# Will this change to a Trainium2 kernel pass its check?

The kernel runs 4 model parts in a row (lintf, samvit, mingru, tinystar) on the 8 cores of one Trainium2 chip. It is written with Tile and Bass and kept as a source tree under src/, which a build step joins into one file. The check builds it, runs it in the instruction-level simulator with the race detector on, and compares the outputs with a reference. The source before the change passes.

## The change

~~~diff
--- a/src/common/exchange.py
+++ b/src/common/exchange.py
@@ -5,7 +5,7 @@
 POOL = mybir.EngineType.Pool
 BUFFERS = {
     "state": ("lin_parts",),
-    "kv": ("sam_k", "sam_v"),
+    "window": ("sam_other",),
     "hidden_in": ("sam_hh",),
     "sums": ("sam_recv",),
     "normed": ("min_h",),
--- a/src/common/project.py
+++ b/src/common/project.py
@@ -1,11 +1,11 @@
 from src.common import mm, vectors
 from src.common.arena import bank
 from src.common.kit import P
-def project(k, s, b, w, x, kts, mts, n, bias, residual=None, ready=None, late=False):
-    out = bank(k, b, [P, mts, n])
-    mms = [vectors.bias_mm(k, out[:, m, :], bias, m, n) for m in range(mts)]
-    rest = [(out[:, m, :], *residual(m)) for m in range(mts)] if residual else []
-    product = list(mm.features(lambda m: out[:, m, :], w, x, range(kts), range(mts), ready))
+def project(k, s, b, w, x, kts, mts, n, bias, residual=None, ready=None, late=False, first=0):
+    out, ms = bank(k, b, [P, mts, n]), range(first, first + mts)
+    mms = [vectors.bias_mm(k, out[:, m - first, :], bias, m, n) for m in ms]
+    rest = [(out[:, m - first, :], *residual(m)) for m in ms] if residual else []
+    product = list(mm.features(lambda m: out[:, m - first, :], w, x, range(kts), ms, ready))
     return out, mm.chain(s.pe, mms + (product + rest if late else rest + product))
 def split_sum(k, s, tag, out, b, after):
     m = s.act.copy(k.t[f"{tag}_x2b"][:], out, after=after)
--- a/src/samvit/attention.py
+++ b/src/samvit/attention.py
@@ -9,7 +9,7 @@
     at = slice(PER * g, PER * g + PER)
     out = bank(k, plan.S[g], [P, PER, P])
     mms = [(out[:, i, :], k.t["sam_rev"][:], pb[:, PER * g + i]) for i in range(PER)]
-    mms += [(out[:, i, :], q[:, PER * g + i, :], keys[:, :, PER * g + i, :]) for i in range(PER)]
+    mms += [(out[:, i, :], q[:, PER * g + i, :], keys[:, PER * g + i, :]) for i in range(PER)]
     m = mm.chain(s.pe, mms)
     m = s.dve.tensor_reduce(mx[:, at], out, X, OP.max, negate=True, after=[m])
     for i in range(PER):
--- a/src/samvit/loads.py
+++ b/src/samvit/loads.py
@@ -1,6 +1,6 @@
 from src.common.stream import cols, rows
 def loads(ins):
-    for w in "kvq":
+    for w in "qkv":
         yield [("sam_w" + w, cols(ins["samvit_w_" + w]))]
     yield [("sam_wo", cols(ins["samvit_w_o"]))]
     for i in range(2):
--- a/src/samvit/plan.py
+++ b/src/samvit/plan.py
@@ -3,8 +3,7 @@
     ("const", "sam_rev", [P, P], BF),
     ("odd", "sam_pb", [P, 6, 2, 64], BF),
     ("odd", "sam_h", [P, 6, 64], BF),
-    ("recv", "sam_k", [P, 2, 6, 64], BF),
-    ("recv", "sam_v", [P, 768], BF),
+    ("recv", "sam_other", [P, 6, 64], BF),
     ("odd", "sam_q", [P, 6, P], BF),
     ("odd", "sam_mx", [P, 6], F32),
     ("odd", "sam_p", [P, 6, P], BF),
@@ -16,22 +15,25 @@
     ("odd", "sam_send", [P, 6, 64], BF, "sam_mix"),
     ("odd", "sam_x2", [P, 6, 64], F32),
     ("odd", "sam_a_c", [P, 4, 64], F32, "sam_x2"),
+    ("odd", "sam_all", [P, 6, P], BF, "sam_x2"),
     ("odd", "sam_x2b", [P, 6, 64], BF),
     ("odd", "sam_a_sq", [P, 4, 64], BF, "sam_x2b"),
     ("odd", "sam_sq", [P, 6, 64], BF),
+    ("odd", "sam_y", [P, 6, 64], BF),
+    ("odd", "sam_v", [P, 768], BF, "sam_sq"),
     ("odd", "sam_c", [P, 6, 64], F32),
     ("odd", "sam_a_t", [P, 6, 64], F32, "sam_c"),
     ("odd", "sam_own", [P, 6, 64], F32, "sam_c"),
+    ("odd", "sam_k", [P, 6, P], BF, "sam_c"),
     ("odd", "sam_rstd", [P, 64], F32),
     ("odd", "sam_a_rstd", [P, 64], F32, "sam_rstd"),
-    ("odd", "min_xt", [P, 4, 320], BF, "sam_x2"),
+    ("odd", "min_xt", [P, 4, 320], BF, "sam_p"),
     ("recv", "sam_hh", [P, 2, 6, 64], BF),
     ("recv", "sam_recv", [P, 6, 64], BF),
-    ("odd", "sam_y", [P, 6, 64], BF),
     ("odd", "sam_rows", [64, 768], BF, "sam_q"),
-    ("odd", "lin_rows0", [64, 512], BF, "sam_pt"),
+    ("odd", "lin_rows0", [64, 512], BF, "sam_rinv"),
 ]
-NORM_A, K, V, Q = (4, 5), 6, (7, 4), 5
+NORM_A, Q, K, V = (4, 5), 5, (6, 7), (4, 3)
 S, PT, DEN, MIX = (6, 7), (4, 5), 0, 1
 OUT, NORM_M = 2, (3, 0)
 MLP, ROWS = (4, 5, 6, 7, 1), 2
--- a/src/samvit/project_in.py
+++ b/src/samvit/project_in.py
@@ -5,21 +5,26 @@
 from src.samvit.config import EPS, FOLD, KT, N, SCALE, WIDTH
 def normed(k, s):
     y, h = k.t["lin_y1"], k.t["sam_h"]
-    norm.feature_norm(k, s, "sam_a", y[:], y[:], h, FOLD, WIDTH, EPS, "samvit_g_a", "samvit_b_a", plan.NORM_A, (None, None), idle=(3, 5, plan.K))
+    norm.feature_norm(k, s, "sam_a", y[:], y[:], h, FOLD, WIDTH, EPS, "samvit_g_a", "samvit_b_a", plan.NORM_A, (None, None), idle=(3, 5, plan.Q))
     s.holds(y, h, *(k.t["sam_a_" + n] for n in ("sq", "c", "t", "rstd")), k.t["ones"], k.t[EPS], k.t["cols_samvit"])
+def own_half(k, s):
+    s.pool.tensor_copy(k.t["sam_all"][:, :, 0:N], k.t["sam_h"][:])
+    s.holds(k.t["sam_h"], k.t["sam_all"])
 def keys_values(k, s):
-    h, k_all, v_all, wv = k.t["sam_h"], k.t["sam_k"], k.t["sam_v"], k.w["sam_wv"]
-    out, m = project.project(k, s, plan.K, mm.column_blocks([k.w["sam_wk"]], KT), lambda kt: h[:, kt, :], KT, KT, N, "samvit_b_k")
-    s.act.copy(k_all[:, 0], out, after=[m], last=[k.banks[plan.K]])
-    marks = []
+    h, keys, v, wv = k.t["sam_all"], k.t["sam_k"], k.t["sam_v"], k.w["sam_wv"]
+    ready = s.dve.tensor_copy(h[:, :, N:P], k.t["sam_other"][:])
+    for g in range(2):
+        at = slice(3 * g, 3 * g + 3)
+        w = mm.column_blocks([k.w["sam_wk"]], KT)
+        out, m = project.project(k, s, plan.K[g], w, lambda kt: h[:, kt, :], KT, 3, P, "samvit_b_k", ready=lambda kt: [ready], first=3 * g)
+        s.act.copy(keys[:, at, :], out, after=[m], last=[k.banks[plan.K[g]]])
     for g in range(2):
         b, at = plan.V[g], slice(g * 384, g * 384 + 384)
-        out = bank(k, b, [N, 384])
-        mms = [vectors.bias_row_mm(k, out[:, c * P : (c + 1) * P], "samvit_b_v", 3 * g + c, N) for c in range(3)]
+        out = bank(k, b, [P, 384])
+        mms = [vectors.bias_row_mm(k, out[:, c * P : (c + 1) * P], "samvit_b_v", 3 * g + c, P) for c in range(3)]
         m = mm.chain(s.pe, mms + [(out, h[:, kt, :], wv[:, kt, at]) for kt in range(KT)])
-        marks.append((s.dve.tensor_copy, s.act.copy)[g](v_all[0:N, at], out, after=[m]))
-    s.holds(h, k_all, v_all, k.t["ident"], k.t["vec_samvit"], k.slot_of["sam_wk"], k.slot_of["sam_wv"], *(k.banks[b] for b in plan.V))
-    return marks
+        (s.dve.tensor_copy, s.act.copy)[g](v[:, at], out, after=[m], last=[k.banks[b]])
+    s.holds(h, keys, v, k.t["sam_other"], k.t["ident"], k.t["vec_samvit"], k.slot_of["sam_wk"], k.slot_of["sam_wv"])
 def queries(k, s):
     h, q = k.t["sam_h"], k.t["sam_q"]
     out, m = project.project(k, s, plan.Q, mm.column_blocks([k.w["sam_wq"]], KT), lambda kt: h[:, kt, :], KT, KT, N, "samvit_b_q")
--- a/src/schedule.py
+++ b/src/schedule.py
@@ -87,17 +87,18 @@
 def samvit(k, take):
     with section(k, "sam_norm") as s:
         project_in.normed(k, s)
-    with section(k, "sam_kv") as s:
-        project_in.keys_values(k, s)
-    exchange.pair_swap(k, "kv", [(k.t["sam_k"][:, 1], k.t["sam_k"][:, 0]), (k.t["sam_v"][64:128, :], k.t["sam_v"][0:64, :])])
+    exchange.pair_swap(k, "window", [(k.t["sam_other"][:], k.t["sam_h"][:])])
     take(4)
     with section(k, "sam_q") as s:
+        project_in.own_half(k, s)
         project_in.queries(k, s)
         rows.to_rows(k, s, k.t["lin_y1"], k.t["lin_rows1"][:], lin_plan.REST[1]["rows"])
         s.holds(k.t["lin_rows1"], k.t["lin_y1"])
     outputs.send(k, "y0", 1)
     vectors.load(k, "tinystar", k.pool)
     first_half_mixed(k)
+    with section(k, "sam_kv") as s:
+        project_in.keys_values(k, s)
     with section(k, "sam_attention") as s:
         sam_second.attend(k, s, sam_attention.run(k, s))
     exchange.pair_swap(k, "hidden_in", [(k.t["sam_hh"][:, 1], k.t["sam_hh"][:, 0])])
~~~

## Review

The diff places several tiles of src/samvit/plan.py over others: the new sam_all over sam_x2, sam_v over sam_sq, sam_k over sam_c, min_xt over sam_p, lin_rows0 over sam_rinv. What are the shapes, the kinds and the alias fields of these tiles and their hosts, where present, in the table before the change, and which banks stand beside NORM_A, K, V and Q?

~~~text
$ cat -n src/samvit/plan.py | sed -n '1,60p'
1	from src.common.kit import BF, F32, P
2	TENSORS = [
3	    ("const", "sam_rev", [P, P], BF),
4	    ("odd", "sam_pb", [P, 6, 2, 64], BF),
5	    ("odd", "sam_h", [P, 6, 64], BF),
6	    ("recv", "sam_k", [P, 2, 6, 64], BF),
7	    ("recv", "sam_v", [P, 768], BF),
8	    ("odd", "sam_q", [P, 6, P], BF),
9	    ("odd", "sam_mx", [P, 6], F32),
10	    ("odd", "sam_p", [P, 6, P], BF),
11	    ("odd", "sam_pt", [P, 6, P], BF),
12	    ("odd", "sam_hid", [P, 12, P], BF, "sam_p"),
13	    ("odd", "sam_rinv", [P, 6, 64], F32),
14	    ("odd", "sam_t", [P, 6, 64], F32, "sam_rinv"),
15	    ("odd", "sam_mix", [P, 6, 64], BF),
16	    ("odd", "sam_send", [P, 6, 64], BF, "sam_mix"),
17	    ("odd", "sam_x2", [P, 6, 64], F32),
18	    ("odd", "sam_a_c", [P, 4, 64], F32, "sam_x2"),
19	    ("odd", "sam_x2b", [P, 6, 64], BF),
20	    ("odd", "sam_a_sq", [P, 4, 64], BF, "sam_x2b"),
21	    ("odd", "sam_sq", [P, 6, 64], BF),
22	    ("odd", "sam_c", [P, 6, 64], F32),
23	    ("odd", "sam_a_t", [P, 6, 64], F32, "sam_c"),
24	    ("odd", "sam_own", [P, 6, 64], F32, "sam_c"),
25	    ("odd", "sam_rstd", [P, 64], F32),
26	    ("odd", "sam_a_rstd", [P, 64], F32, "sam_rstd"),
27	    ("odd", "min_xt", [P, 4, 320], BF, "sam_x2"),
28	    ("recv", "sam_hh", [P, 2, 6, 64], BF),
29	    ("recv", "sam_recv", [P, 6, 64], BF),
30	    ("odd", "sam_y", [P, 6, 64], BF),
31	    ("odd", "sam_rows", [64, 768], BF, "sam_q"),
32	    ("odd", "lin_rows0", [64, 512], BF, "sam_pt"),
33	]
34	NORM_A, K, V, Q = (4, 5), 6, (7, 4), 5
35	S, PT, DEN, MIX = (6, 7), (4, 5), 0, 1
36	OUT, NORM_M = 2, (3, 0)
37	MLP, ROWS = (4, 5, 6, 7, 1), 2
~~~

src/samvit/plan.py answers it: sam_x2, sam_rinv and sam_c take 1536 bytes a partition, sam_sq and sam_y 768 each, and min_xt takes 2560, more than sam_p alone. From the diff's hunk in src/schedule.py: in what order do the sections around samvit run, and where is lin_rows0 filled?

~~~text
$ cat -n src/schedule.py | sed -n '40,119p'
40	        groups[16:16] = [tin_loads.past(ins, "k"), tin_loads.past(ins, "v")]
41	        take = Stream(k, groups, ORDER).take
42	        pid = setup.first(k, take)
43	        take(3)
44	        sam_bias.load(k, k.sp, pid)
45	        setup.zeros(k)
46	        lintf(k, take)
47	        samvit(k, take)
48	        mingru(k, take)
49	        tinystar(k, take)
50	def lintf(k, take):
51	    with section(k, "lin_in") as s:
52	        state.run(k, s, norm_in.run(k, s, norm_in.stats(k, s)))
53	    exchange.all_gather(k, "state", k.t["lin_parts"][:], k.t["lin_part"][:].rearrange(FLAT), "R p c -> S p R c")
54	    take(6, sent="lin_part")
55	    vectors.load(k, "samvit", k.pool)
56	    vectors.load(k, "mingru", k.pool)
57	    with section(k, "lin_q") as s:
58	        query.run(k, s)
59	    with section(k, "cols_lintf") as s:
60	        vectors.columns(k, s, "lintf", 2)
61	    with section(k, "lin_attend1") as s:
62	        x2 = lin_second.output(k, s, 1, mix.mixed(k, s, 1, mix.state(k, s)))
63	        ready = lin_second.normed(k, s, 1, *x2)
64	        tables.use(k, "gelu")
65	        ring = Ring(*lin_plan.REST[1]["ring"])
66	        lin_second.down(k, s, ring, 1, x2[0], lin_second.up(k, s, ring, ready))
67	    tables.use(k, "ln_exp")
68	    with section(k, "cols_samvit") as s:
69	        vectors.columns(k, s, "samvit", 3)
70	def first_half_mixed(k):
71	    with section(k, "lin_mixed0") as s:
72	        mix.mixed(k, s, 0)
73	def first_half_output(k):
74	    with section(k, "lin_output0") as s:
75	        lin_second.output(k, s, 0, None)
76	def first_half_norm(k):
77	    with section(k, "lin_norm0") as s:
78	        lin_second.normed(k, s, 0, None, None)
79	def first_half_mlp(k):
80	    with section(k, "lin_mlp0") as s:
81	        ring = Ring(*lin_plan.REST[0]["ring"])
82	        marks = lin_second.up(k, s, ring)
83	        tables.use(k, "ln_exp")
84	        m = lin_second.down(k, s, ring, 0, None, marks)
85	        rows.to_rows(k, s, k.t["lin_y0"], k.t["lin_rows0"][:], lin_plan.REST[0]["rows"], [m])
86	        s.holds(k.t["lin_rows0"])
87	def samvit(k, take):
88	    with section(k, "sam_norm") as s:
89	        project_in.normed(k, s)
90	    with section(k, "sam_kv") as s:
91	        project_in.keys_values(k, s)
92	    exchange.pair_swap(k, "kv", [(k.t["sam_k"][:, 1], k.t["sam_k"][:, 0]), (k.t["sam_v"][64:128, :], k.t["sam_v"][0:64, :])])
93	    take(4)
94	    with section(k, "sam_q") as s:
95	        project_in.queries(k, s)
96	        rows.to_rows(k, s, k.t["lin_y1"], k.t["lin_rows1"][:], lin_plan.REST[1]["rows"])
97	        s.holds(k.t["lin_rows1"], k.t["lin_y1"])
98	    outputs.send(k, "y0", 1)
99	    vectors.load(k, "tinystar", k.pool)
100	    first_half_mixed(k)
101	    with section(k, "sam_attention") as s:
102	        sam_second.attend(k, s, sam_attention.run(k, s))
103	    exchange.pair_swap(k, "hidden_in", [(k.t["sam_hh"][:, 1], k.t["sam_hh"][:, 0])])
104	    take(6)
105	    first_half_output(k)
106	    tables.use(k, "gelu")
107	    with section(k, "sam_mlp") as s:
108	        sam_second.mlp(k, s)
109	    exchange.pair_swap(k, "sums", [(k.t["sam_recv"][:], k.t["sam_send"][:])])
110	    with section(k, "tin_pair_keys") as s:
111	        tin_keys.pair_keys(k, s)
112	    tables.use(k, "ln_exp")
113	    with section(k, "min_cols") as s:
114	        vectors.columns(k, s, "mingru", 0)
115	    with section(k, "min_gain") as s:
116	        stats.fold_gain(k, s)
117	def mingru(k, take):
118	    with section(k, "sam_finish") as s:
119	        stats.normed(k, s, sam_second.finish(k, s, 4))
~~~

src/schedule.py places the swap before take(4) at line 93, and first_half_mixed at line 100 will now run before keys_values; min_xt's filling is not shown, and lin_rows0 is filled at line 85. From the BUFFERS hunk: how does pair_swap in src/common/exchange.py order the send after sam_h is written, and the reader of sam_other after arrival?

~~~text
$ cat -n src/common/exchange.py | sed -n '1,80p'
1	from contextlib import contextmanager
2	from concourse import mybir
3	from concourse.replica_groups import get_hbm_peer
4	from src.common.plan import GROUPS
5	POOL = mybir.EngineType.Pool
6	BUFFERS = {
7	    "state": ("lin_parts",),
8	    "kv": ("sam_k", "sam_v"),
9	    "hidden_in": ("sam_hh",),
10	    "sums": ("sam_recv",),
11	    "normed": ("min_h",),
12	    "x": ("min_x",),
13	    "z": ("min_z",),
14	    "step": ("tin_hh",),
15	    "step_sums": ("tin_parts",),
16	    "y3": ("tin_rows",),
17	}
18	@contextmanager
19	def opened(k, gathers):
20	    outs = [k.t[n][:] for names in BUFFERS.values() for n in names] + [g[:, :] for g in gathers.values()]
21	    names = [*BUFFERS, *gathers]
22	    with k.tc.collective(replica_groups=GROUPS, sems=len(names), shared_outs=outs) as cc:
23	        k.cc, k.cc_sem = cc, dict(zip(names, cc.sems))
24	        yield
25	def all_gather(k, name, dst, src, pattern):
26	    inc = k.cc.remote_dma_broadcast_einops(dst, src, remote_sem=k.cc_sem[name], repeat=pattern)
27	    k.cc.wait_inc(k.cc_sem[name], inc, acquire=[dst])
28	def all_to_all(k, name, dst, src, pattern):
29	    inc = k.cc.remote_dma_broadcast_einops(dst, src, remote_sem=k.cc_sem[name], rearrange=pattern)
30	    k.cc.wait_inc(k.cc_sem[name], inc, acquire=[dst])
31	def pair_swap(k, name, moves):
32	    sem = k.cc_sem[name]
33	    for arm in k.tc.SwitchCoreId([POOL], n=128):
34	        to = get_hbm_peer(arm.pa)
35	        for dst, src in moves:
36	            k.cc.remote_dma(dst, src, remote_sem=sem, pid=to.peer_pid, routing_id=to.peer_routing_id, dma_engine_mask=to.peer_dma_mask)
37	    k.cc.wait_inc(sem, 16 * len(moves), acquire=[dst for dst, _ in moves])
~~~

src/common/exchange.py answers it: pair_swap sends under SwitchCoreId, then wait_inc acquires sam_other after 16 times one move; ordering after sam_h's writers rests on Tile. Open hazards: alias overlap of sam_all, sam_v, sam_k, min_xt and lin_rows0, bank reuse by K and V, narrow bias operands, lost waits. Which lines of src/ name these tiles or their hosts?

~~~text
$ grep -rnE 'sam_(k|v|x2b?|sq|y|rinv|t|p|pt|hid|rows)"|min_xt|lin_rows0|sam_c"|f"\{tag\}_|f"\{n(ame)?\}_' src
src/outputs.py:6:    return {name: k.nc.dram_tensor(f"{name}_all", list(shape), BF) for name, shape in SHAPES.items()}
src/outputs.py:11:        return [(lambda r: r * 64, k.t["sam_rows"][:])]
src/samvit/project_in.py:11:    h, k_all, v_all, wv = k.t["sam_h"], k.t["sam_k"], k.t["sam_v"], k.w["sam_wv"]
src/samvit/plan.py:6:    ("recv", "sam_k", [P, 2, 6, 64], BF),
src/samvit/plan.py:7:    ("recv", "sam_v", [P, 768], BF),
src/samvit/plan.py:10:    ("odd", "sam_p", [P, 6, P], BF),
src/samvit/plan.py:11:    ("odd", "sam_pt", [P, 6, P], BF),
src/samvit/plan.py:12:    ("odd", "sam_hid", [P, 12, P], BF, "sam_p"),
src/samvit/plan.py:13:    ("odd", "sam_rinv", [P, 6, 64], F32),
src/samvit/plan.py:14:    ("odd", "sam_t", [P, 6, 64], F32, "sam_rinv"),
src/samvit/plan.py:17:    ("odd", "sam_x2", [P, 6, 64], F32),
src/samvit/plan.py:18:    ("odd", "sam_a_c", [P, 4, 64], F32, "sam_x2"),
src/samvit/plan.py:19:    ("odd", "sam_x2b", [P, 6, 64], BF),
src/samvit/plan.py:20:    ("odd", "sam_a_sq", [P, 4, 64], BF, "sam_x2b"),
src/samvit/plan.py:21:    ("odd", "sam_sq", [P, 6, 64], BF),
src/samvit/plan.py:22:    ("odd", "sam_c", [P, 6, 64], F32),
src/samvit/plan.py:23:    ("odd", "sam_a_t", [P, 6, 64], F32, "sam_c"),
src/samvit/plan.py:24:    ("odd", "sam_own", [P, 6, 64], F32, "sam_c"),
src/samvit/plan.py:27:    ("odd", "min_xt", [P, 4, 320], BF, "sam_x2"),
src/samvit/plan.py:30:    ("odd", "sam_y", [P, 6, 64], BF),
src/samvit/plan.py:31:    ("odd", "sam_rows", [64, 768], BF, "sam_q"),
src/samvit/plan.py:32:    ("odd", "lin_rows0", [64, 512], BF, "sam_pt"),
src/samvit/attention.py:20:    p, pt = k.t["sam_p"], k.t["sam_pt"]
src/samvit/attention.py:26:    pt, v, rinv, mix = k.t["sam_pt"], k.t["sam_v"], k.t["sam_rinv"], k.t["sam_mix"]
src/samvit/second.py:7:    y, mix, x2, x2b, hh = (k.t[n] for n in ("lin_y1", "sam_mix", "sam_x2", "sam_x2b", "sam_hh"))
src/samvit/second.py:29:    y, own, recv = k.t["sam_y"], k.t["sam_own"], k.t["sam_recv"]
src/schedule.py:85:        rows.to_rows(k, s, k.t["lin_y0"], k.t["lin_rows0"][:], lin_plan.REST[0]["rows"], [m])
src/schedule.py:86:        s.holds(k.t["lin_rows0"])
src/schedule.py:92:    exchange.pair_swap(k, "kv", [(k.t["sam_k"][:, 1], k.t["sam_k"][:, 0]), (k.t["sam_v"][64:128, :], k.t["sam_v"][0:64, :])])
src/schedule.py:121:    exchange.all_gather(k, "x", k.t["min_x"][:], k.t["sam_y"][:, 0:4, :].rearrange(FLAT), "R p c -> S p R c")
src/schedule.py:125:    with section(k, "sam_rows") as s:
src/schedule.py:126:        rows.to_rows(k, s, k.t["sam_y"], k.t["sam_rows"][:], sam_plan.ROWS)
src/schedule.py:127:        s.holds(k.t["sam_y"], k.t["sam_rows"], k.t["ident"])
src/common/norm.py:19:    sq, t, rstd = k.t[f"{tag}_sq"], k.t[f"{tag}_t"], k.t[f"{tag}_rstd"]
src/common/norm.py:24:        src = k.t[f"{tag}_c"][:]
src/common/project.py:11:    m = s.act.copy(k.t[f"{tag}_x2b"][:], out, after=after)
src/common/project.py:12:    return m, s.dve.tensor_copy(k.t[f"{tag}_x2"][:], out, after=[m], last=[k.banks[b]])
src/common/exchange.py:8:    "kv": ("sam_k", "sam_v"),
src/mingru/stats.py:13:    x, sq, rs, sh = k.t["sam_y"][:, 0:KT, :], k.t["min_ssq"], k.t["min_srs"], k.t["min_sh"]
src/mingru/stats.py:19:    s.holds(k.t["sam_y"], sq, rs, sh, k.t["ones"], k.t[EPS])
(41 lines in all)
~~~

src/common/exchange.py shows one wait per swap and leaves order to Tile. Where are section, holds, bank, the placement kinds odd and recv, and the bias helpers defined?

~~~text
$ grep -rnE 'def (section|holds|bank|chain|features|bias_mm|bias_row_mm|to_rows|feature_norm|column_blocks|place|tensors|open|allocate)\b|"odd"|"recv"|class |idle' src/common
src/common/mm.py:1:def chain(pe, mms, after=(), last=()):
src/common/mm.py:9:def idle(k, s, n, b, after=()):
src/common/mm.py:22:def features(out, w, x, kts, mts, ready=None):
src/common/mm.py:26:def column_blocks(w, per):
src/common/norm.py:16:def feature_norm(k, s, tag, x, xb, h, kts, width, eps, gain, shift, banks, after, idle=(0, 0, 0)):
src/common/norm.py:26:        mm.idle(k, s, idle[0], banks[1])
src/common/norm.py:31:    mm.idle(k, s, idle[1], idle[2])
src/common/section.py:3:class Lane:
src/common/section.py:24:class Section:
src/common/section.py:29:    def holds(self, *tensors):
src/common/section.py:36:def section(k, name):
src/common/kit.py:8:class Kit:
src/common/arena.py:3:PRIVATE = ("const", "recv", "keys")
src/common/arena.py:4:SHARED = ("even", "odd")
src/common/arena.py:48:def bank(k, i, shape, dtype=F32, base=0):
src/common/stream.py:21:class Stream:
src/common/rows.py:4:def to_rows(k, s, y, rows, b, after=(), copy=None):
src/common/vectors.py:34:def bias_mm(k, out, name, chunk, n):
src/common/vectors.py:37:def bias_row_mm(k, out, name, chunk, m):
src/common/ring.py:1:class Ring:
~~~

The greps list mm.idle called at src/common/norm.py lines 26 and 31, and the arena's bank at src/common/arena.py line 48. The diff passes idle=(3, 5, plan.Q), so bank 5, while NORM_A is (4, 5). From that: in src/common/norm.py, which statistic lies in banks[1] when line 31 idles into idle[2], and when is it read?

~~~text
$ cat -n src/common/norm.py | sed -n '1,60p'
1	from src.common import mm, vectors
2	from src.common.arena import bank
3	from src.common.kit import ACT, OP, P
4	def spread(ap, n, m):
5	    return ap.unsqueeze(1).broadcast_to([P, n, m])
6	def inverse_root(k, s, out, var, scale, eps, after, last=()):
7	    m = s.act.activation(out, var, ACT.Ln, bias=k.t[eps][:], scale=scale, after=after, last=last)
8	    return s.act.activation(out, out, ACT.Exp, scale=-0.5, after=[m])
9	def reciprocal(k, s, out, in_, eps, after, last=()):
10	    m = s.act.activation(out, in_, ACT.Ln, bias=k.t[eps][:] if eps else 0.0, after=after, last=last)
11	    return s.act.activation(out, out, ACT.Exp, scale=-1.0, after=[m])
12	def affine(s, who, out, in_, g, b, after):
13	    if who == "act":
14	        return s.act.activation(out, in_, ACT.Identity, bias=b, scale=g, after=after)
15	    return s.dve.tensor_scalar(out, in_, g, b, OP.mult, OP.add, after=after)
16	def feature_norm(k, s, tag, x, xb, h, kts, width, eps, gain, shift, banks, after, idle=(0, 0, 0)):
17	    _, nd, n = x.shape
18	    nk = len(kts)
19	    sq, t, rstd = k.t[f"{tag}_sq"], k.t[f"{tag}_t"], k.t[f"{tag}_rstd"]
20	    src, m = x, after[0]
21	    if shift is not None:
22	        tot = bank(k, banks[0], [P, n])
23	        m = mm.chain(s.pe, ((tot, k.t["ones"][:], xb[:, kt, :]) for kt in kts), after=[after[1]])
24	        src = k.t[f"{tag}_c"][:]
25	        m = s.dve.scalar_tensor_tensor(src, spread(tot, nd, n), -1.0 / width, x, OP.mult, OP.add, after=[m, after[0]], last=[k.banks[banks[0]]])
26	        mm.idle(k, s, idle[0], banks[1])
27	    centred = m
28	    m = s.act.activation(sq[:], src, ACT.Square, after=[m])
29	    var = bank(k, banks[1], [P, n])
30	    m = mm.chain(s.pe, ((var, k.t["ones"][:], sq[:, kt, :]) for kt in kts), after=[m], last=[sq])
31	    mm.idle(k, s, idle[1], idle[2])
32	    for lo, hi in ((0, nd), (nd, nk)):
33	        if hi > lo:
34	            g = s.dve.tensor_tensor(t[:, lo:hi, :], src[:, kts[lo] : kts[lo] + hi - lo, :], vectors.spread(k, gain, lo, hi, n), OP.mult, after=[centred])
35	    m = inverse_root(k, s, rstd[:], var, 1.0 / width, eps, [m], last=[k.banks[banks[1]]])
36	    out = h if shift is None else t
37	    m = s.dve.tensor_tensor(out[:, 0:nk, :], t[:, 0:nk, :], spread(rstd[:], nk, n), OP.mult, after=[m, g])
38	    if shift is not None:
39	        m = s.dve.tensor_tensor(h[:, 0:nk, :], t[:, 0:nk, :], vectors.spread(k, shift, 0, nk, n), OP.add, after=[m])
40	    return [m] * nk
~~~

src/common/norm.py calls mm.idle(k, s, idle[1], idle[2]), a function the second grep placed at src/common/mm.py line 9. Which bytes of the named bank do its matmuls write, with what start flag, which operands do they read, and in what order do they stand on the engine behind other chains?

~~~text
$ cat -n src/common/mm.py | sed -n '1,40p'
1	def chain(pe, mms, after=(), last=()):
2	    mms = list(mms)
3	    pe.wait(*after)
4	    for i, (out, lhsT, rhs, *marks) in enumerate(mms):
5	        if marks:
6	            pe.wait(*marks[0])
7	        inst = pe.engine.matmul(out, lhsT, rhs, start=i == 0, stop=i == len(mms) - 1)
8	    return pe.count(inst, last)
9	def idle(k, s, n, b, after=()):
10	    s.pe.wait(*after)
11	    ones, out = k.t["ones"], k.banks[b]
12	    for i in range(n):
13	        inst = s.pe.engine.matmul(out[:, :], ones[:], ones[:, 0:1].broadcast_to([128, 512]), start=True, stop=True)
14	    if n:
15	        s.pe.count(inst, [out])
16	        s.holds(ones)
17	def transposes(pe, pairs, ident, after=(), last=()):
18	    pe.wait(*after)
19	    for out, in_ in pairs:
20	        inst = pe.engine.transpose(out, in_, ident)
21	    return pe.count(inst, last)
22	def features(out, w, x, kts, mts, ready=None):
23	    for kt in kts:
24	        for i, m in enumerate(mts):
25	            yield (out(m), w(kt, m), x(kt), ready(kt)) if ready and i == 0 else (out(m), w(kt, m), x(kt))
26	def column_blocks(w, per):
27	    return lambda kt, m: w[m // per][:, kt, m % per * 128 : (m % per + 1) * 128]
28	def row_blocks(w, per):
29	    return lambda kt, m: w[kt // per][:, kt % per, m * 128 : (m + 1) * 128]
~~~

src/common/section.py defines Lane at line 3 and Section at line 24 by the grep. Whether a bank or tile reuse within one section or between sections is ordered depends on it: what do after and last turn into?

~~~text
$ cat -n src/common/section.py | sed -n '1,60p'
1	from contextlib import contextmanager
2	NAMES = ("pe", "act", "dve", "pool")
3	class Lane:
4	    def __init__(self, name, engine, sem, done):
5	        self.engine, self.sem, self.done, self.n, self.passed = engine, sem, done, 0, {}
6	        self.serial = name == "pool"
7	    def wait(self, *marks):
8	        for lane, n in filter(None, marks):
9	            if self.passed.get(id(lane), 0) < n:
10	                self.engine.wait_ge(lane.sem, n)
11	                self.passed[id(lane)] = n
12	    def count(self, inst, last=()):
13	        inst.then_inc(self.sem, 1)
14	        self.n += 1
15	        if last:
16	            self.done.setdefault((self.sem, self.n), []).extend(t[:] for t in last)
17	        return self, self.n
18	    def __getattr__(self, name):
19	        call = getattr(self.engine, name)
20	        def counted(*args, after=(), last=(), **kw):
21	            self.wait(*after, (self, self.n) if self.serial else None)
22	            return self.count(call(*args, **kw), last)
23	        return counted
24	class Section:
25	    def __init__(self, k):
26	        self.done, self.held = {}, []
27	        self.lanes = [Lane(n, getattr(k, n), k.sems[n], self.done) for n in NAMES]
28	        self.pe, self.act, self.dve, self.pool = self.lanes
29	    def holds(self, *tensors):
30	        self.held += [t[:] for t in tensors]
31	    def close(self):
32	        for lane in self.lanes:
33	            if lane.n:
34	                self.done.setdefault((lane.sem, lane.n), []).extend(self.held)
35	@contextmanager
36	def section(k, name):
37	    s = Section(k)
38	    with k.tc.tile_critical(name=name, done=s.done):
39	        yield s
40	        s.close()
~~~

The grep placed PRIVATE and SHARED kinds at src/common/arena.py lines 3 and 4 and bank at line 48. How does the arena place a tile that names a host, is an overlap that runs past the host's end refused, and is a bank one Tile tensor or a fresh view?

~~~text
$ cat -n src/common/arena.py | sed -n '1,70p'
1	from contextlib import contextmanager
2	from src.common.kit import BF, F32, P
3	PRIVATE = ("const", "recv", "keys")
4	SHARED = ("even", "odd")
5	SLOT = 4608
6	def size_of(shape, dtype):
7	    n = 4 if dtype == F32 else 2
8	    for s in shape[1:]:
9	        n *= s
10	    return (n + 31) // 32 * 32
11	def layout(plans, slots):
12	    end = {r: 0 for r in PRIVATE + SHARED}
13	    spots = {}
14	    for plan in plans:
15	        at = {r: end[r] if r in PRIVATE else 0 for r in end}
16	        for region, name, shape, dtype, *over in plan:
17	            assert name not in spots, name
18	            if over:
19	                spots[name] = spots[over[0]]
20	                continue
21	            spots[name] = (region, at[region])
22	            at[region] += size_of(shape, dtype)
23	        for r in end:
24	            end[r] = max(end[r], at[r])
25	    base, total = {}, slots * SLOT * 2
26	    for r in PRIVATE + SHARED:
27	        base[r], total = total, total + end[r]
28	    return {name: base[region] + at for name, (region, at) in spots.items()}, total
29	def check_apart(plans, spots, apart):
30	    size = {name: size_of(shape, dtype) for plan in plans for _, name, shape, dtype, *_ in plan}
31	    for ones, others in apart:
32	        for a in ones:
33	            for b in others:
34	                assert spots[a] + size[a] <= spots[b] or spots[b] + size[b] <= spots[a], (a, b)
35	@contextmanager
36	def placed(k, plans, slots, apart=()):
37	    nc = k.nc
38	    spots, total = layout(plans, slots)
39	    check_apart(plans, spots, apart)
40	    with nc.sbuf_tensor("arena", [P, total // 2], BF) as arena:
41	        base = nc.lookup_mloc(arena).addr
42	        for plan in plans:
43	            for _, name, shape, dtype, *_ in plan:
44	                k.t[name] = nc.alloc_sbuf_tensor_at(name, list(shape), dtype, offset=base + spots[name])
45	        k.slots = [nc.alloc_sbuf_tensor_at(f"slot{i}", [P, SLOT], BF, offset=base + i * SLOT * 2) for i in range(slots)]
46	        k.banks = [nc.alloc_psum_tensor(f"bank{i}", [P, 512], F32) for i in range(8)]
47	        yield
48	def bank(k, i, shape, dtype=F32, base=0):
49	    n = 1
50	    for s in shape[1:]:
51	        n *= s
52	    ap = k.banks[i][:, :]
53	    if dtype == BF:
54	        ap = ap.bitcast(BF)
55	    ap = ap[base : base + shape[0], 0:n]
56	    if len(shape) == 3:
57	        ap = ap.rearrange("p (a b) -> p a b", a=shape[1])
58	    return ap
~~~

src/common/norm.py answers: line 29 puts var in banks[1], bank 5, line 35 reads it on act after line 30 alone; src/common/mm.py line 13 writes the whole idle bank, now 5. src/common/arena.py: hosts share offsets and apart pairs are asserted. The q-k-v load order remains open: how does src/common/stream.py assign slots, and can take(4) before keys_values reach a held slot?

~~~text
$ cat -n src/common/stream.py | sed -n '1,60p'
1	from math import prod
2	from src.common.arena import SLOT
3	from src.common.kit import P
4	RUN = 512
5	SEMS = 4
6	PATTERNS = {1: ("p (a) -> p a",), 2: ("p (a b) -> p a b",), 3: ("p (a b c) -> p a b c",)}
7	def whole(src, *shape):
8	    return [(lambda v: v, src)], shape
9	def strips(src, *shape):
10	    n = shape[-1]
11	    return [(lambda v, c=c: v[:, :, c : min(c + RUN, n)], src[:, :, c : min(c + RUN, n)]) for c in range(0, n, RUN)], shape
12	def cols(w, lo=0, hi=None):
13	    hi = w.shape[1] if hi is None else hi
14	    return strips(w[:, lo:hi].rearrange("(k p) n -> p k n", p=P), w.shape[0] // P, hi - lo)
15	def rows(w, lo, hi):
16	    return strips(w[lo * P : hi * P, :].rearrange("(k p) n -> p k n", p=P), hi - lo, w.shape[1])
17	def side_by_side(*ws):
18	    kk, n = ws[0].shape
19	    pieces = [(lambda v, i=i: v[:, :, i, :], w[:, :].rearrange("(k p) n -> p k n", p=P)) for i, w in enumerate(ws)]
20	    return pieces, (kk // P, len(ws), n)
21	class Stream:
22	    def __init__(self, k, groups, order):
23	        self.k, self.groups, self.order, self.next = k, list(groups), order, 0
24	        self.sems = [k.tc.alloc_semaphore(f"load{i}") for i in range(SEMS)]
25	        self.gates = k.tc.alloc_semaphore("gate")
26	    def load(self, queue):
27	        k, i, group, sem = self.k, self.order[self.next], self.groups[self.next], self.sems[self.next % SEMS]
28	        slot, at, n, done = k.slots[i], 0, 0, {}
29	        with k.tc.tile_critical(name=f"load{self.next}", done=done):
30	            for name, (pieces, shape) in group:
31	                size = prod(shape)
32	                view = slot[:, at : at + size].rearrange(*PATTERNS[len(shape)], **dict(zip("abc", shape)))
33	                for select, src in pieces:
34	                    queue.dma_start(out=select(view), in_=src).then_inc(sem, 16)
35	                    n += 16
36	                k.w[name], k.slot_of[name] = view, slot
37	                at += size
38	            assert at <= SLOT, group
39	            done[(sem, n)] = [slot[:]]
40	        self.next += 1
41	    def gate(self, name, sent):
42	        k, t = self.k, self.k.t[name][:]
43	        with k.tc.tile_critical(name=f"gate_{name}", done={(self.gates, 1): [t]}):
44	            (k.sp.clobber_nop if sent else k.sp.keepalive_nop)([k.sp.lower_ap(t)])
45	            k.sp.nop().then_inc(self.gates, 1)
46	    def take(self, n, sent=None, arrived=None, queue=None):
47	        if sent or arrived:
48	            self.gate(sent or arrived, bool(sent))
49	        for _ in range(n):
50	            self.load(queue or self.k.sp)
~~~

src/common/arena.py line 34 asserts that listed pairs of tiles lie apart, which could refuse a moved min_xt, lin_rows0 or sam_v. Where is the apart list set, which order of slots does ORDER give, how many slots are there, and how large are the takes?

~~~text
$ grep -rnE 'apart|APART|ORDER|SLOTS|slots|take\(|"min_x|min_xt' src
src/tinystar/keys.py:34:        b, credit = ring.take()
src/samvit/plan.py:27:    ("odd", "min_xt", [P, 4, 320], BF, "sam_x2"),
src/schedule.py:28:SLOTS = 16
src/schedule.py:30:ORDER = [*range(16), 0, 6, 7, 8, 9, 10, 11, 12, 13, 1, 2]
src/schedule.py:35:        es.enter_context(arena.placed(k, PLANS, SLOTS, min_plan.APART))
src/schedule.py:41:        take = Stream(k, groups, ORDER).take
src/schedule.py:43:        take(3)
src/schedule.py:54:    take(6, sent="lin_part")
src/schedule.py:93:    take(4)
src/schedule.py:104:    take(6)
src/schedule.py:121:    exchange.all_gather(k, "x", k.t["min_x"][:], k.t["sam_y"][:, 0:4, :].rearrange(FLAT), "R p c -> S p R c")
src/schedule.py:122:    take(1, arrived="min_h")
src/schedule.py:136:    take(4, sent="min_zs")
src/schedule.py:144:    take(2)
src/common/arena.py:11:def layout(plans, slots):
src/common/arena.py:25:    base, total = {}, slots * SLOT * 2
src/common/arena.py:29:def check_apart(plans, spots, apart):
src/common/arena.py:31:    for ones, others in apart:
src/common/arena.py:36:def placed(k, plans, slots, apart=()):
src/common/arena.py:38:    spots, total = layout(plans, slots)
src/common/arena.py:39:    check_apart(plans, spots, apart)
src/common/arena.py:45:        k.slots = [nc.alloc_sbuf_tensor_at(f"slot{i}", [P, SLOT], BF, offset=base + i * SLOT * 2) for i in range(slots)]
src/common/stream.py:28:        slot, at, n, done = k.slots[i], 0, 0, {}
src/common/stream.py:46:    def take(self, n, sent=None, arrived=None, queue=None):
src/common/gelu.py:7:        ms, (b, credit) = range(lo, min(lo + per, hts)), ring.take()
src/common/gelu.py:18:        ms, (b, credit) = range(lo, lo + per), ring.take()
src/common/ring.py:4:    def take(self):
src/common/exchange.py:12:    "x": ("min_x",),
src/setup.py:13:    take(1, queue=k.act)
src/mingru/plan.py:4:    ("recv", "min_x", [P, 8, 256], BF),
src/mingru/plan.py:18:    ("even", "min_x2", [P, 4, 40], F32),
src/mingru/plan.py:19:    ("even", "min_x2b", [P, 4, 40], BF),
src/mingru/plan.py:29:APART = [(("lin_x2", "lin_hn", "lin_hid", "lin_y0"), ("min_own", "min_zs")), (("lin_x2", "lin_hn"), ("min_th", "min_feed", "min_side", "min_keep", "min_shut", "min_trail"))]
src/mingru/own.py:4:    x, xt, own = k.t["min_x"], k.t["min_xt"], k.t["min_own"]
~~~

src/common/stream.py and ORDER answer: take(4) at line 93 reaches slots short of index 16, where slot 0 first recurs; src/mingru/plan.py line 29's APART names no moved tile. The bias operands remain: in src/common/vectors.py, at lines 34 and 37 by the earlier grep, do bias_mm and bias_row_mm accept a width of P instead of N, or is an operand too narrow?

~~~text
$ cat -n src/common/vectors.py | sed -n '1,45p'
1	from src.common import mm
2	from src.common.arena import bank
3	from src.common.kit import BF, F32, P
4	ROWS = {
5	    "first": (("lintf_g_a", 4), ("lintf_b_a", 4), ("lintf_b_k", 4), ("lintf_b_v", 4)),
6	    "lintf": (("lintf_b_q", 4), ("lintf_b_o", 4), ("lintf_g_m", 4), ("lintf_b_m", 4), ("lintf_b_mup", 16), ("lintf_b_mdown", 4)),
7	    "samvit": (("samvit_g_a", 6), ("samvit_b_a", 6), ("samvit_b_q", 6), ("samvit_b_k", 6), ("samvit_b_v", 6), ("samvit_b_o", 6),
8	               ("samvit_g_m", 6), ("samvit_b_m", 6), ("samvit_b_up", 12), ("samvit_b_down", 6)),
9	    "mingru": (("mingru_g_a", 4), ("mingru_b_u", 1), ("mingru_b_f", 1), ("mingru_b_o", 4), ("mingru_g_m", 4)),
10	    "tinystar": (("tinystar_g_a", 6), ("tinystar_b_a", 6), ("tinystar_b_q", 6), ("tinystar_b_kk", 1), ("tinystar_b_vv", 1), ("tinystar_b_o", 6),
11	                 ("tinystar_g_m", 6), ("tinystar_b_m", 6), ("tinystar_b_up", 3), ("tinystar_b_down", 6)),
12	}
13	COLUMNS = {"first": 8, "lintf": 16, "samvit": 48, "mingru": 14, "tinystar": 40}
14	PLACE = {name: (layer, sum(n for _, n in rows[:i])) for layer, rows in ROWS.items() for i, (name, _) in enumerate(rows)}
15	def load(k, layer, queue):
16	    vec, sem, done, n = k.t[f"vec_{layer}"], k.sems["vectors_pool" if queue is k.pool else "vectors"], {}, 0
17	    with k.tc.tile_critical(name=f"vec_{layer}", done=done):
18	        for name, rows in ROWS[layer]:
19	            at = PLACE[name][1]
20	            if name[:-1] in k.ins:
21	                pieces = [(vec[at : at + 1, c * 64 : c * 64 + 64], k.ins[name[:-1]][None, :]) for c in range(2)]
22	            else:
23	                pieces = [(vec[at : at + rows, :], k.ins[name].rearrange("(c n) -> c n", n=P))]
24	            for dst, src in pieces:
25	                queue.dma_start(out=dst, in_=src).then_inc(sem, 16)
26	                n += 16
27	        done[(sem, n)] = [vec[:]]
28	def column(k, name, chunk=0):
29	    layer, at = PLACE[name]
30	    return k.t[f"cols_{layer}"][:, at + chunk : at + chunk + 1]
31	def spread(k, name, lo, hi, n):
32	    layer, at = PLACE[name]
33	    return k.t[f"cols_{layer}"][:, at + lo : at + hi].unsqueeze(2).broadcast_to([P, hi - lo, n])
34	def bias_mm(k, out, name, chunk, n):
35	    layer, at = PLACE[name]
36	    return out, k.t[f"vec_{layer}"][:], k.t["ident"][:, at + chunk : at + chunk + 1].broadcast_to([P, n])
37	def bias_row_mm(k, out, name, chunk, m):
38	    layer, at = PLACE[name]
39	    return out, k.t["ident"][:, at + chunk : at + chunk + 1].broadcast_to([P, m]), k.t[f"vec_{layer}"][:]
40	PLAN = [("const", f"vec_{layer}", [P, P], BF) for layer in ROWS] + [("const", f"cols_{layer}", [P, n], F32) for layer, n in COLUMNS.items()]
41	def columns(k, s, layer, b):
42	    tp = bank(k, b, [P, P], BF)
43	    m = mm.transposes(s.pe, [(tp, k.t[f"vec_{layer}"][:])], k.t["ident"][:])
44	    cols = k.t[f"cols_{layer}"]
45	    s.dve.tensor_copy(cols[:], tp[:, 0 : COLUMNS[layer]], after=[m])
~~~

src/common/vectors.py lines 34 to 39 answer the width question: both helpers broadcast one column of ident to the given width, so P is accepted. The hazard that weighs most stays bank 5 in sam_norm. Does the check on the changed kernel report a race there between the matmuls of mm.idle and the activation that reads var?

## Verdict

1. The change swaps sam_h instead of keys and values, turns K into a pair of banks, and changes the idle bank in normed from plan.K to plan.Q.
2. Before: NORM_A was (4, 5) and plan.K was 6. src/common/norm.py line 29 put var in bank 5; line 31 idled into bank 6, which holds no statistic.
3. Now plan.Q is 5. After the var chain (line 30), line 31 issues five matmuls that write all of bank 5 (src/common/mm.py lines 11 to 13). Its after is empty, so pe waits for nothing.
4. Line 35 reads var on act after the mark of line 30 alone (lines 6 and 7). Lane.wait in src/common/section.py lines 7 to 11 emits just those marks, so nothing orders this read with the idle writes: a data race, and var may become sums of ones. This weighs most and should fire.
5. Slots: ORDER reuses slot 0 at its seventeenth load; src/schedule.py line 104 comes after keys_values, so take(4) at line 93 is closed as a hazard.
6. Placement: src/mingru/plan.py line 29 lists no moved tile, so the assertion is closed. sam_v fits sam_sq plus sam_y, 768 + 768 bytes; sam_k and sam_all fit hosts of 1536.
7. Bias widths are closed by src/common/vectors.py lines 34 to 39.
8. Still open, unread: attention's and second's use of the aliased tiles, and Tile's handling of hosts; likely harmless beside step 4.

Forecast: data race.

## The check

~~~text
tile_stack_lintf_samvit_mingru_tinystar.py: 50 modules, 1488 lines
E   concourse.bass_interp.WorkerRaceCondition: Worker process crashed during simulation: 1 (exit code 1), 2 (exit code 1), 4 (exit code 1), 5 (exit code 1), 6 (exit code 1), 7 (exit code 1), 8 (exit code 1)
E   Worker 1 raised bass_rust.PsumBankConflict: PSUM bank conflict (core 0): Activation READ(bank5) and the earlier PE WRITE(bank5) both use PSUM bank 5, partitions 0-31, and nothing orders them: the earlier instruction is PE instruction #296 and engine Activation is only synchronized with PE instructions through #295. Two engines may not access one 2048-byte PSUM bank within the same 32-partition quadrant at the same time, reads included and whether or not their bytes overlap (here partitions 0-127 on PE and 0-127 on Activation): the bank is one single-ported RAM per partition and the hardware does not arbitrate. On trn2 the NEFF runs to completion and NRT reports TRAINIUM_NC_ERROR_TYPE_PSUM_COLLISION (NRT_EXEC_COMPLETED_WITH_ERR, code 1004), a colliding read can return corrupted data and a colliding Activation or DVE write is mostly dropped; measured for every pairing of a PE write, an Activation read or write and a DVE read or write in one block, clean across quadrants and across banks. Order the two with a semaphore wait, or put them on different banks. (neuron-cc's scheduler fen
E   Prior Instruction I-874 :  PE Matmult out=[dt.float32@bank5_set:[[512, 128], [1, 512]]] in=[dt.bfloat16@timed_kernel/ones_96_set:[[128, 128], [0, 512]], dt.bfloat16@timed_kernel/ones_96_set:[[128, 128], [1, 128]]] start_tensor_calc=True stop_tensor_calc=True tile_size=(128, 128) tile_position=(0, 0)  layer=timed_kernel
E   Current Instruction I-883 : ACT Activation wait:S[lane_pe]>=25 out=[dt.float32@timed_kernel/sam_a_rstd_164_set:[[64, 128], [1, 64]]] in=[dt.float32@bank5_set:[[512, 128], [1, 64]], dt.float32@timed_kernel/eps6_99_set:[[1, 128], [1, 1]], 0.0013020833333333333, 0] func=ActivationFunctionType.Ln  update:S[lane_act]++1 layer=timed_kernel
E   Prior WRITE AP: PhysicalAccessPattern(ap=[[512, 128], [1, 512]], offset=0, dtype=dt.float32, dynamic_ap_info=None, memref='bank5', memsetref='bank5_set', shape_register=None, bass_ap=None)
E   Current READ AP: PhysicalAccessPattern(ap=[[512, 128], [1, 64]], offset=0, dtype=dt.float32, dynamic_ap_info=None, memref='bank5', memsetref='bank5_set', shape_register=None, bass_ap=None)
E   Prior Instruction Traceback:
E     File "test_sim_stack_lintf_samvit_mingru_tinystar.py", line 1161, in test_tile_stack_lintf_samvit_mingru_tinystar
E       _rtest()
E     File "test_sim_stack_lintf_samvit_mingru_tinystar.py", line 867, in test_tile_stack_lintf_samvit_mingru_tinystar
E       _ret = tile_stack_lintf_samvit_mingru_tinystar_kernel(tc, ins, outs)
E     File "src/main.py:6, in tile_stack_lintf_samvit_mingru_tinystar_kernel
E       schedule__run(tc, ins, outs)
E     File "src/schedule.py:47, in schedule__run
E       schedule__samvit(k, take)
E     File "src/schedule.py:89, in schedule__samvit
E       samvit_project_in__normed(k, s)
E     File "src/samvit/project_in.py:8, in samvit_project_in__normed
E       common_norm__feature_norm(k, s, "sam_a", y[:], y[:], h, samvit_config__FOLD, samvit_config__WIDTH, samvit_config__EPS, "samvit_g_a", "samvit_b_a", samvit_plan__NORM_A, (None, None), idle=(3, 5, samvit_plan__Q))
E     File "src/common/norm.py:31, in common_norm__feature_norm
E       common_mm__idle(k, s, idle[1], idle[2])
E     File "src/common/mm.py:13, in common_mm__idle
E       inst = s.pe.engine.matmul(out[:, :], ones[:], ones[:, 0:1].broadcast_to([128, 512]), start=True, stop=True)
E   Current Instruction Traceback:
E     File "test_sim_stack_lintf_samvit_mingru_tinystar.py", line 1161, in test_tile_stack_lintf_samvit_mingru_tinystar
E       _rtest()
E     File "test_sim_stack_lintf_samvit_mingru_tinystar.py", line 867, in test_tile_stack_lintf_samvit_mingru_tinystar
E       _ret = tile_stack_lintf_samvit_mingru_tinystar_kernel(tc, ins, outs)
E     File "src/main.py:6, in tile_stack_lintf_samvit_mingru_tinystar_kernel
E       schedule__run(tc, ins, outs)
E     File "src/schedule.py:47, in schedule__run
E       schedule__samvit(k, take)
E     File "src/schedule.py:89, in schedule__samvit
E       samvit_project_in__normed(k, s)
E     File "src/samvit/project_in.py:8, in samvit_project_in__normed
E       common_norm__feature_norm(k, s, "sam_a", y[:], y[:], h, samvit_config__FOLD, samvit_config__WIDTH, samvit_config__EPS, "samvit_g_a", "samvit_b_a", samvit_plan__NORM_A, (None, None), idle=(3, 5, samvit_plan__Q))
E     File "src/common/norm.py:35, in common_norm__feature_norm
E       m = common_norm__inverse_root(k, s, rstd[:], var, 1.0 / width, eps, [m], last=[k.banks[banks[1]]])
E     File "src/common/norm.py:7, in common_norm__inverse_root
E       m = s.act.activation(out, var, common_kit__ACT.Ln, bias=k.t[eps][:], scale=scale, after=after, last=last)
E     File "src/common/section.py:22, in counted
E       return self.count(call(*args, **kw), last)
E   (The other workers' errors are in this exception's `raised`, and on stderr.)
1 failed
~~~

## Finding the cause

The check reported the race on bank 5: act reads var at src/common/norm.py line 35 while pe's idle matmul from line 31 writes the bank. The patch sends the idle matmuls back to bank 6, now named plan.K[0]. Does the check then pass, or does one of the hazards left open, such as the aliased tiles, show?

The message names an Activation read of bank 5 against PE matmult #296, with act synchronized with PE through #295. The matmult comes from src/common/mm.py line 13, called at src/common/norm.py line 31, and the read is the Ln at line 7, called at line 35. The var chain of line 30 puts var in bank 5, and its mark is what the Ln waits for (S[lane_pe]>=25). The five idle matmuls follow on pe with no wait and each writes all 512 columns of the bank. In src/samvit/project_in.py line 8 the change replaced plan.K, then 6, by plan.Q, which is 5, the same as NORM_A[1]. Bank 6 is now plan.K[0], apart from both statistics.

~~~diff
--- a/src/samvit/project_in.py
+++ b/src/samvit/project_in.py
@@ -5,7 +5,7 @@
 from src.samvit.config import EPS, FOLD, KT, N, SCALE, WIDTH
 def normed(k, s):
     y, h = k.t["lin_y1"], k.t["sam_h"]
-    norm.feature_norm(k, s, "sam_a", y[:], y[:], h, FOLD, WIDTH, EPS, "samvit_g_a", "samvit_b_a", plan.NORM_A, (None, None), idle=(3, 5, plan.Q))
+    norm.feature_norm(k, s, "sam_a", y[:], y[:], h, FOLD, WIDTH, EPS, "samvit_g_a", "samvit_b_a", plan.NORM_A, (None, None), idle=(3, 5, plan.K[0]))
     s.holds(y, h, *(k.t["sam_a_" + n] for n in ("sq", "c", "t", "rstd")), k.t["ones"], k.t[EPS], k.t["cols_samvit"])
 def own_half(k, s):
     s.pool.tensor_copy(k.t["sam_all"][:, :, 0:N], k.t["sam_h"][:])
~~~

The race on bank 5 should disappear, since the idle matmuls write bank 6 while var stays in bank 5. The kernel likely passes, as the slots, bias widths and tile sizes that were read show no other fault; the reads of the aliased tiles in attention remain unread.

~~~text
tile_stack_lintf_samvit_mingru_tinystar.py: 50 modules, 1488 lines
Relative error of output 0 in the simulator: 2.576e-03
Relative error of output 1 in the simulator: 3.557e-03
Relative error of output 2 in the simulator: 4.698e-03
Relative error of output 3 in the simulator: 5.228e-03
1 passed
~~~

## Why

In src/samvit/project_in.py line 8 the change passes plan.Q, which is 5, as the idle bank for line 31 of src/common/norm.py, while NORM_A is (4, 5), so var also lies in bank 5. Line 31 issues five idle matmuls after the var chain of line 30, and the Ln called at line 35 waits for that chain alone. The run stopped with WorkerRaceCondition, worker 1 raising PsumBankConflict: the Ln reads bank 5, PE instruction #296 writes it, and Activation is synchronized with PE through #295. Replacing plan.Q by plan.K[0], bank 6, was the one edit, and the check then passed.

In sam_norm, idle matmuls issued after the var chain failed when they wrote var's bank and held when they wrote bank 6, while those of line 26, issued before that chain, wrote var's bank in the passing versions too.

Read before the verdict: src/samvit/plan.py:1-60, src/schedule.py:40-119, src/common/exchange.py:1-80, src/common/norm.py:1-60, src/common/mm.py:1-40, src/common/section.py:1-60, src/common/arena.py:1-70, src/common/stream.py:1-60, src/common/vectors.py:1-45.
